# Will this change to a Trainium2 kernel pass its check?

The kernel runs 3 model parts in a row (mamba780, stable3, mt5d) on the 8 cores of one Trainium2 chip. It is written with Tile and Bass and kept as a source tree under src/, which a build step joins into one file. The check builds it, runs it in the instruction-level simulator with the race detector on, and compares the outputs with a reference. The source before the change passes.

## The change

~~~diff
--- a/src/schedule.py
+++ b/src/schedule.py
@@ -83,19 +83,21 @@
     cached.load_last()
     sm.row_parts(1, sc.out)
     mix.group_total(0)
+    mix.pairs(0, 8, 4, cached)
     sm.row_maximum(1, own, 2)
     sc.chunk()
     sc.chunk()
     sm.exponents(1, sc.out, 2)
     sm.row_parts(2, sc.out)
-    mix.pairs(0, 8, 4, cached)
+    mix.pairs(8, 8, 6, cached)
     sm.row_maximum(2, own, 2)
-    mix.pairs(8, 8, 6, cached)
     mix.group_total(1)
     handover = Handover(core, s)
     mix.pairs(16, 8, 3, cached)
     sm.exponents(2, sc.out, 2)
     new = sm.new_weights(own)
+    mix.open()
+    mix.fold(0, 16)
     mix.pairs(24, 8, 4, cached)
     t = mt5_plan.Weights(core, t_gains, handover.mem_side)
     out.load_near()
@@ -106,10 +108,9 @@
     t.load_o(1)
     t.load_cq()
     mix.group_total(2)
-    mix.begin(new, new_token.v)
-    mix.fold(0, 24)
+    mix.new_token(new, new_token.v)
     mix.pairs(32, 8, 6, cached)
-    mix.fold(24, 40)
+    mix.fold(16, 40)
     mix.finish(0, 40)
     mix.pairs(40, 4, 3, cached)
     mix.fold(40, 44)
--- a/src/stable3/values.py
+++ b/src/stable3/values.py
@@ -2,7 +2,7 @@
 from src.common.types import ACT, ALU, BF, F32, P
 from src.stable3 import config as c
 from src.stable3.softmax import GROUP
-FOLDS = 4
+FOLDS = 5
 class Mix:
     def __init__(self, core, w, tables, p):
         nc, t, parts = core.nc, w.late.tile, len(c.PARTS)
@@ -17,8 +17,11 @@
         bs = slice(g * GROUP, (g + 1) * GROUP)
         for s in range(c.SLO):
             self.add_total(self.total[:, :, bs], self.core.consts.ones[:], self.by_slo[:, s, :, bs])
-    def begin(self, new, v):
-        core, nc, t, parts = self.core, self.core.nc, self.w.late.tile, len(c.PARTS)
+    def open(self):
+        self.sums = self.core.arena.bank(0, [P, c.PAIRS, 2, c.HEADS], name="s_ops")
+        self.add = BankGroup(self.core.nc, c.HEADS + FOLDS * len(c.PARTS))
+    def new_token(self, new, v):
+        core, nc, t = self.core, self.core.nc, self.w.late.tile
         diag = t([c.B, c.HEADS, c.B], BF, name="s_pdiag")
         for n in range(c.HEADS):
             nc.vector.tensor_scalar(diag[:, n, :], core.consts.ident[: c.B, : c.B], new[:, n : n + 1], None, op0=ALU.mult)
@@ -27,8 +30,6 @@
         self.inverse = t([c.E, c.B, c.HEADS], F32, name="s_linv")
         nc.scalar.activation(self.inverse[:].rearrange("e b n -> e n b"), self.total[: c.E, :, :], ACT.Ln)
         nc.scalar.activation(self.inverse[:], self.inverse[:], ACT.Exp, scale=-1.0)
-        self.sums = core.arena.bank(0, [P, c.PAIRS, 2, c.HEADS], name="s_ops")
-        self.add = BankGroup(nc, c.HEADS + FOLDS * parts)
         by_b = self.sums[:].rearrange("e a b n -> e (a b) n")
         for n in range(c.HEADS):
             self.add(by_b[:, :, n], v[:, n * c.E : n * c.E + P], diag[:, n, :])
~~~

## Review

The change moves the opening of the PSUM sums and the first fold ahead of the new-token matmuls, and shifts two pairs batches earlier. Which statements surround these calls in src/schedule.py, and what else sits between the old and new places?

~~~text
$ cat -n src/schedule.py | sed -n '40,119p'
40	    kt.pump(CHUNK, banks=(1, 2, 3, 7))
41	    t_gains = t_gains.columns(core)
42	    tab = tables.Tables(core, s)
43	    folded.diagonals(1, by_act=False)
44	    Warmer(core, 6, "parts").run(3)
45	    y0 = m_out.finish()
46	    folded.tile(1)
47	    folded.tile(2)
48	    folded.rows()
49	    cached = stable_plan.Values(core)
50	    for i in (0, 2, 4):
51	        cached.load(i)
52	    xn = norm.normalized(core, s, y0)
53	    kt.pump(CHUNK, "aavav")
54	    h = norm.transposed(core, s, xn)
55	    kt.load_beside(3, after=1)
56	    folded.scale_singles()
57	    new_token = qkv.Turned(core, s, folded.ps)
58	    qkv.project(h, folded, 0, range(12))
59	    new_token.turn_queries()
60	    qkv.project(h, folded, 1, range(6))
61	    turned = new_token.queries()
62	    qkv.project(h, folded, 1, range(6, 12))
63	    spread = scores.spread_queries(core, s, tab, turned, kt)
64	    kt.load_beside(5, after=3)
65	    new_token.keys_and_values()
66	    out = stable_plan.Output(core)
67	    sc, sm = scores.CacheScores(core, s, kt, spread), softmax.Softmax(core, s)
68	    mix = values.Mix(core, s, tab, sm.p)
69	    sc.chunk()
70	    sc.chunk()
71	    cached.load_beside(1, kt.keys.raw[5])
72	    cached.load_beside(3, cached.tiles[0])
73	    own = new_token.own_scores()
74	    sm.row_parts(0, sc.out)
75	    kt.pump(4, "avav", kt.BESIDE)
76	    sm.row_maximum(0, own, 2)
77	    kt.pump(3, "ava", kt.BESIDE)
78	    sm.exponents(0, sc.out, 2)
79	    kt.pump(CHUNK, "vavav", kt.BESIDE)
80	    kt.pump(CHUNK, "avava", kt.BESIDE)
81	    sc.chunk()
82	    sc.chunk()
83	    cached.load_last()
84	    sm.row_parts(1, sc.out)
85	    mix.group_total(0)
86	    sm.row_maximum(1, own, 2)
87	    sc.chunk()
88	    sc.chunk()
89	    sm.exponents(1, sc.out, 2)
90	    sm.row_parts(2, sc.out)
91	    mix.pairs(0, 8, 4, cached)
92	    sm.row_maximum(2, own, 2)
93	    mix.pairs(8, 8, 6, cached)
94	    mix.group_total(1)
95	    handover = Handover(core, s)
96	    mix.pairs(16, 8, 3, cached)
97	    sm.exponents(2, sc.out, 2)
98	    new = sm.new_weights(own)
99	    mix.pairs(24, 8, 4, cached)
100	    t = mt5_plan.Weights(core, t_gains, handover.mem_side)
101	    out.load_near()
102	    t.load_memory()
103	    t.load_memory_weights()
104	    stream.depth = SHALLOW
105	    t.load_o(0)
106	    t.load_o(1)
107	    t.load_cq()
108	    mix.group_total(2)
109	    mix.begin(new, new_token.v)
110	    mix.fold(0, 24)
111	    mix.pairs(32, 8, 6, cached)
112	    mix.fold(24, 40)
113	    mix.finish(0, 40)
114	    mix.pairs(40, 4, 3, cached)
115	    mix.fold(40, 44)
116	    mix.pairs(44, 4, 4, cached)
117	    mix.fold(44, 48)
118	    mixes = handover.mixes(mix.finish(40, 48))
119	    t.load_qkv(mix.out)
~~~

The lines show pairs(0, 8, 4) at line 91 after the exponents of group 1, and mix.begin at 109 just before the first fold at 110. How do Mix.pairs, fold, finish and begin use the sums bank and BankGroup in src/stable3/values.py?

~~~text
$ cat -n src/stable3/values.py | sed -n '1,80p'
1	from src.common.matmul import BankGroup
2	from src.common.types import ACT, ALU, BF, F32, P
3	from src.stable3 import config as c
4	from src.stable3.softmax import GROUP
5	FOLDS = 4
6	class Mix:
7	    def __init__(self, core, w, tables, p):
8	        nc, t, parts = core.nc, w.late.tile, len(c.PARTS)
9	        self.core, self.tables, self.w = core, tables, w
10	        self.by_pair = p[:].rearrange("p n (a c) -> p a c n", c=c.COMBOS)
11	        self.by_slo = p[:].rearrange("p n (b s) -> p s n b", s=c.SLO)
12	        self.total = core.arena.bank(5, [P, c.HEADS, c.B], name="s_lps")
13	        self.add_total = BankGroup(nc, c.SLO * c.PAIRS * 2 // GROUP + c.HEADS)
14	        self.folded = core.arena.over("s_qspread", [P, c.PAIRS, parts, c.HEADS], BF, name="s_pv")
15	        self.out = t([c.E, c.B, c.HEADS], BF, name="s_mix")
16	    def group_total(self, g):
17	        bs = slice(g * GROUP, (g + 1) * GROUP)
18	        for s in range(c.SLO):
19	            self.add_total(self.total[:, :, bs], self.core.consts.ones[:], self.by_slo[:, s, :, bs])
20	    def begin(self, new, v):
21	        core, nc, t, parts = self.core, self.core.nc, self.w.late.tile, len(c.PARTS)
22	        diag = t([c.B, c.HEADS, c.B], BF, name="s_pdiag")
23	        for n in range(c.HEADS):
24	            nc.vector.tensor_scalar(diag[:, n, :], core.consts.ident[: c.B, : c.B], new[:, n : n + 1], None, op0=ALU.mult)
25	        for n in range(c.HEADS):
26	            self.add_total(self.total[:, n, :], core.consts.ones[: c.B, :], diag[:, n, :])
27	        self.inverse = t([c.E, c.B, c.HEADS], F32, name="s_linv")
28	        nc.scalar.activation(self.inverse[:].rearrange("e b n -> e n b"), self.total[: c.E, :, :], ACT.Ln)
29	        nc.scalar.activation(self.inverse[:], self.inverse[:], ACT.Exp, scale=-1.0)
30	        self.sums = core.arena.bank(0, [P, c.PAIRS, 2, c.HEADS], name="s_ops")
31	        self.add = BankGroup(nc, c.HEADS + FOLDS * parts)
32	        by_b = self.sums[:].rearrange("e a b n -> e (a b) n")
33	        for n in range(c.HEADS):
34	            self.add(by_b[:, :, n], v[:, n * c.E : n * c.E + P], diag[:, n, :])
35	    def pairs(self, first, count, bank, values):
36	        core, nc, parts = self.core, self.core.nc, len(c.PARTS)
37	        ps = core.arena.bank(bank, [P, count, parts, c.HEADS], name=f"s_pvps{first}")
38	        add = BankGroup(nc, count * c.BLOCKS)
39	        for j in range(count):
40	            for k in range(c.BLOCKS):
41	                combos = c.combos(k)
42	                add(
43	                    ps[:, j, c.FIRST_PART[k] : c.FIRST_PART[k + 1], :],
44	                    values.block(first + j, k),
45	                    self.by_pair[:, first + j, combos[0] : combos[-1] + 1, :],
46	                )
47	        mask = self.tables.holds[:].unsqueeze(1).unsqueeze(3).to_broadcast([P, count, parts, c.HEADS])
48	        nc.vector.tensor_tensor(self.folded[:, first : first + count, :, :], ps[:], mask, op=ALU.mult)
49	    def fold(self, first, last):
50	        pairs = slice(first, last)
51	        for part, (k, combo) in enumerate(c.PARTS):
52	            self.add(self.sums[:, pairs, combo // c.SLO, :], self.tables.fold[:, k, :], self.folded[:, pairs, part, :])
53	    def finish(self, first, last):
54	        bs = slice(2 * first, 2 * last)
55	        by_b = self.sums[:].rearrange("e a b n -> e (a b) n")
56	        self.core.nc.vector.tensor_tensor(self.out[:, bs, :], by_b[: c.E, bs, :], self.inverse[:, bs, :], op=ALU.mult)
57	        return self.out
~~~

Mix.begin opened sums in bank 0 and BankGroup with a declared count; folded lies over s_qspread, and pairs writes it. The four folds in the new order are 0-16, 16-40, 40-44 and 44-48, while FOLDS becomes 5. What other code in src/ touches banks, BankGroup, FOLDS or s_qspread?

~~~text
$ grep -rnE 'arena\.(bank|over)|BankGroup|FOLDS|qspread|\.fold\(' src
src/stable3/norm.py:28:        ps = core.arena.bank(bank, [P, blocks, P], BF, name=f"s_xt{bank}")
src/stable3/values.py:1:from src.common.matmul import BankGroup
src/stable3/values.py:5:FOLDS = 4
src/stable3/values.py:12:        self.total = core.arena.bank(5, [P, c.HEADS, c.B], name="s_lps")
src/stable3/values.py:13:        self.add_total = BankGroup(nc, c.SLO * c.PAIRS * 2 // GROUP + c.HEADS)
src/stable3/values.py:14:        self.folded = core.arena.over("s_qspread", [P, c.PAIRS, parts, c.HEADS], BF, name="s_pv")
src/stable3/values.py:30:        self.sums = core.arena.bank(0, [P, c.PAIRS, 2, c.HEADS], name="s_ops")
src/stable3/values.py:31:        self.add = BankGroup(nc, c.HEADS + FOLDS * parts)
src/stable3/values.py:37:        ps = core.arena.bank(bank, [P, count, parts, c.HEADS], name=f"s_pvps{first}")
src/stable3/values.py:38:        add = BankGroup(nc, count * c.BLOCKS)
src/stable3/tables.py:23:        ps = core.arena.bank(1, [P, c.BLOCKS, c.E], BF, name="s_tableps")
src/stable3/fold.py:1:from src.common.matmul import BankGroup
src/stable3/fold.py:21:        nc, bank, self.spare = self.core.nc, self.core.arena.bank, spare
src/stable3/fold.py:24:        self.halves = [BankGroup(nc, BLOCKS + c.KX) for _ in range(2)]
src/stable3/fold.py:25:        self.bias = BankGroup(nc, c.KD * BLOCKS)
src/stable3/fold.py:44:        ps = self.core.arena.bank(PAIRS[self.turn % 2], [P, 2, 512], name=f"s_foldps{k}")
src/stable3/scores.py:1:from src.common.matmul import BankGroup
src/stable3/scores.py:8:    out = w.small.tile([P, len(c.PARTS), c.HEADS, c.PAIRS], BF, name="s_qspread")
src/stable3/scores.py:12:        ps = core.arena.bank(3 - k % 2, [P, c.HEADS, c.PAIRS, 2], name=f"s_qsps{k}")
src/stable3/scores.py:31:            self.ps = self.core.arena.bank((2, 6, 7)[bank], [P, PAIRS_A_BANK, c.COMBOS, c.HEADS], name=f"s_sps{bank}")
src/stable3/scores.py:32:            self.add = BankGroup(self.core.nc, PAIRS_A_BANK * c.BLOCKS)
src/stable3/softmax.py:21:        ps = self.core.arena.bank(bank, [c.B, c.HEADS, c.SHI], name=f"s_maxps{g}")
src/stable3/softmax.py:29:        ps = core.arena.bank(bank, [P, GROUP], BF, name=f"s_maxrow{g}")
src/stable3/qkv.py:31:        ps = self.core.arena.bank(2, [c.E, c.HEADS, c.B], BF, name="s_qtps")
src/stable3/oproj.py:11:    ps = core.arena.bank(5, [P, c.NEAR], name="s_nearps")
src/stable3/oproj.py:23:            self.ps = self.core.arena.bank(0, [P, c.FAR], name="s_farps")
src/stable3/keys.py:24:        return self.core.arena.bank(b, [P, PER_BANK, P], BF, name=f"s_kt{self.done}bank{b}")
src/mamba780/mix.py:7:    ps = core.arena.bank(6, [P, c.T], name="m_linkps")
src/mamba780/mix.py:14:    ps = core.arena.bank(2, [P, c.VB, P], BF, name="m_valps")
src/mamba780/mix.py:25:    ps = core.arena.bank(3, [P, c.VB, c.T], name="m_mixps")
src/mamba780/mix.py:43:    total = core.arena.bank(2, [P, 1], name="m_sqps")
src/mamba780/inproj.py:2:from src.common.matmul import BankGroup
src/mamba780/inproj.py:33:        self.ps = core.arena.bank(bank, [P, blocks, c.T], F32, name=name)
src/mamba780/inproj.py:34:        self.add = BankGroup(core.nc, blocks * c.KD)
src/mamba780/decay.py:8:    ps = core.arena.bank(6, [P, c.HEADS], F32, name="m_dtps")
src/mamba780/vectors.py:23:        ps = core.arena.bank(7, [P, c.HEADS, c.KD], BF, name="m_wdtps")
src/mamba780/conv.py:24:    ps = core.arena.bank(bank, [P, len(blocks), c.T], name=f"m_conv{bank}")
src/mamba780/outproj.py:20:            ps = core.arena.bank(4 + b, [P, PER_BANK], name=f"m_yps{b}")
src/mamba780/outproj.py:35:        ps = core.arena.bank(1, [P, c.COLS], name="m_ysum")
src/schedule.py:110:    mix.fold(0, 24)
(66 lines in all)
~~~

The grep showed s_qspread made at src/stable3/scores.py line 8 and score banks 2, 6 and 7 at line 31. When do the chunks read spread, and in which banks do they write?

~~~text
$ cat -n src/stable3/scores.py | sed -n '1,65p'
1	from src.common.matmul import BankGroup
2	from src.common.types import ACT, ALU, BF, F32, P
3	from src.stable3 import config as c
4	PAIRS_A_BANK = 16
5	PAIRS_A_CHUNK = 8
6	def spread_queries(core, w, tables, turned, kt):
7	    nc = core.nc
8	    out = w.small.tile([P, len(c.PARTS), c.HEADS, c.PAIRS], BF, name="s_qspread")
9	    for k in range(c.BLOCKS):
10	        if k > 1:
11	            kt.pump(1, "a")
12	        ps = core.arena.bank(3 - k % 2, [P, c.HEADS, c.PAIRS, 2], name=f"s_qsps{k}")
13	        nc.tensor.matmul(ps[:], lhsT=tables.spread_block(k), rhs=turned[:], start=True, stop=True)
14	        for part in range(c.FIRST_PART[k], c.FIRST_PART[k + 1]):
15	            src = ps[:, :, :, c.PARTS[part][1] // c.SLO]
16	            mask = tables.holds[:, part : part + 1]
17	            if part % 3 == 0:
18	                nc.scalar.activation(out[:, part, :, :], src, ACT.Copy, scale=mask)
19	            else:
20	                nc.vector.tensor_scalar(out[:, part, :, :], src, mask, None, op0=ALU.mult)
21	    return out
22	class CacheScores:
23	    def __init__(self, core, w, kt, queries):
24	        self.core, self.kt, self.queries = core, kt, queries
25	        self.out = w.small.tile([P, c.B * c.SLO], F32, name="s_s")
26	        self.chunks = 0
27	    def chunk(self):
28	        pairs = range(self.chunks * PAIRS_A_CHUNK, (self.chunks + 1) * PAIRS_A_CHUNK)
29	        bank = pairs[0] // PAIRS_A_BANK
30	        if pairs[0] % PAIRS_A_BANK == 0:
31	            self.ps = self.core.arena.bank((2, 6, 7)[bank], [P, PAIRS_A_BANK, c.COMBOS, c.HEADS], name=f"s_sps{bank}")
32	            self.add = BankGroup(self.core.nc, PAIRS_A_BANK * c.BLOCKS)
33	        for pair in pairs:
34	            for k in range(c.BLOCKS):
35	                combos = c.combos(k)
36	                self.add(
37	                    self.ps[:, pair % PAIRS_A_BANK, combos[0] : combos[-1] + 1, :],
38	                    self.kt.block(pair, k),
39	                    self.queries[:, c.FIRST_PART[k] : c.FIRST_PART[k + 1], :, pair],
40	                )
41	        self.chunks += 1
42	        if pairs[-1] % PAIRS_A_BANK == PAIRS_A_BANK - 1:
43	            self._own_heads(bank)
44	    def _own_heads(self, bank):
45	        nc = self.core.nc
46	        flat = self.ps[:].rearrange("p a c n -> p (a c) n")
47	        cols = slice(bank * PAIRS_A_BANK * c.COMBOS, (bank + 1) * PAIRS_A_BANK * c.COMBOS)
48	        for n in range(c.HEADS):
49	            rows = slice(n * c.SHI, (n + 1) * c.SHI)
50	            (nc.vector.tensor_copy if n % 2 else nc.scalar.copy)(self.out[rows, cols], flat[rows, :, n])
~~~

Folded s_pv is placed over s_qspread, chunks read queries at src/stable3/scores.py lines 36 to 40, and two chunks come after the moved pairs(0, 8, 4). Which docs pages describe placed tiles, overlap and release order in Tile?

~~~text
$ grep -rnE 'offset=|overlap|releas|deadlock' docs
(library or docs, not printed)
~~~

The chunk code was shown but not the code of what stands between the moved pairs and the last chunks. What do row_parts, row_maximum and exponents in src/stable3/softmax.py issue on which engine?

~~~text
$ cat -n src/stable3/softmax.py | sed -n '1,65p'
1	from src.common.transpose import transpose
2	from src.common.types import ACT, ALU, AX, BF, F32, P
3	from src.stable3 import config as c
4	GROUP = 32
5	class Softmax:
6	    def __init__(self, core, w):
7	        t = w.small.tile
8	        self.core = core
9	        self.p = t([P, c.HEADS, c.B * c.SLO], BF, name="s_p")
10	        core.nc.gpsimd.memset(self.p[:], 0.0)
11	        self.flat = t([P, c.B * c.SLO], BF, name="s_exp")
12	        self.part = t([P, c.B], BF, name="s_pmax")
13	        self.top = t([c.B, c.HEADS], BF, name="s_max")
14	        self.wide = t([c.B, c.HEADS, c.SHI], BF, name="s_maxwide")
15	        self.new = t([c.B, c.HEADS], F32, name="s_pnew")
16	    def row_parts(self, g, s):
17	        by_b = self._by_b(g, s)
18	        self.core.nc.vector.tensor_reduce(self.part[:, self._bs(g)], by_b, axis=AX.X, op=ALU.max)
19	    def row_maximum(self, g, own, bank):
20	        nc, bs = self.core.nc, self._bs(g)
21	        ps = self.core.arena.bank(bank, [c.B, c.HEADS, c.SHI], name=f"s_maxps{g}")
22	        flat = ps[bs, :, :].rearrange("b n s -> b (n s)")
23	        nc.tensor.matmul(flat, lhsT=self.part[:, bs], rhs=self.core.consts.ident[:], start=True, stop=True)
24	        nc.vector.tensor_reduce(self.top[bs, :], ps[bs, :, :], axis=AX.X, op=ALU.max)
25	        nc.vector.tensor_tensor(self.top[bs, :], self.top[bs, :], own[bs, :], op=ALU.max)
26	        nc.vector.tensor_copy(self.wide[bs, :, :], self.top[bs, :].unsqueeze(2).to_broadcast([GROUP, c.HEADS, c.SHI]))
27	    def exponents(self, g, s, bank):
28	        core, nc, bs = self.core, self.core.nc, self._bs(g)
29	        ps = core.arena.bank(bank, [P, GROUP], BF, name=f"s_maxrow{g}")
30	        nc.tensor.transpose(ps[:], self.wide[bs, :, :].rearrange("b n s -> b (n s)"), core.consts.ident[bs, bs])
31	        by_b, cols = self._by_b(g, s), self._cols(g)
32	        nc.vector.tensor_tensor(by_b, by_b, ps[:].unsqueeze(2).to_broadcast([P, GROUP, c.SLO]), op=ALU.subtract)
33	        nc.scalar.activation(self.flat[:, cols], s[:, cols], ACT.Exp, scale=c.SCALE)
34	        for n in range(c.HEADS):
35	            rows = slice(n * c.SHI, (n + 1) * c.SHI)
36	            nc.vector.tensor_copy(self.p[rows, n, cols], self.flat[rows, cols])
37	    def _bs(self, g):
38	        return slice(g * GROUP, (g + 1) * GROUP)
39	    def _cols(self, g):
40	        return slice(g * GROUP * c.SLO, (g + 1) * GROUP * c.SLO)
41	    def _by_b(self, g, s):
42	        return s[:, self._cols(g)].rearrange("p (b s) -> p b s", s=c.SLO)
43	    def new_weights(self, own):
44	        nc, new = self.core.nc, self.new
45	        nc.vector.tensor_tensor(new[:], own[:], self.top[:], op=ALU.subtract)
46	        nc.scalar.activation(new[:], new[:], ACT.Exp, scale=c.SCALE)
47	        return new
~~~

row_maximum in src/stable3/softmax.py lines 20 to 26 has a PE matmul in bank 2 and DVE work, and the docs grep named 02-tile.md line 48 on tile offsets. What does that page say of overlap, of overwriting while old readers follow, and of errors?

~~~text
$ cat -n docs/trainium-docs/programming-models/02-tile.md | sed -n '25,85p'
(library or docs, not printed)
~~~

The page 02-tile.md line 48 says that a placed tile's first write waits for the last use of the earlier tile on its bytes, so the mask multiply likely waits for the final chunk. Which scheduling mode, priority or other tile users does src/ set?

~~~text
$ grep -rnE 'manual_schedule|schedul|priority|TileContext|tile_pool|psum_pool|sbuf_pool|reuse_waits|skip_group_check' src
src/main.py:1:from src import schedule
src/main.py:32:    with tc.sbuf_pool(name="arena", bufs=1) as sbuf, tc.psum_pool(name="banks", bufs=1) as psum:
src/main.py:35:        with tc.manual_schedule():
src/main.py:36:            schedule.run(core)
src/common/matmul.py:6:        return self.nc.tensor.matmul(out, lhsT=lhsT, rhs=rhs, start=first, stop=self.done == self.total, skip_group_check=True)
~~~

src/main.py line 35 puts the whole schedule in manual_schedule. The PE stream from the moved pairs to the last chunk must not wait for DVE work behind the mask multiply. Which banks and copies do the key pumps in src/stable3/keys.py use, and which tiles do chunks read as kt.block?

~~~text
$ cat -n src/stable3/keys.py | sed -n '1,75p'
1	from src.common.transpose import transpose
2	from src.common.types import BF, P
3	from src.stable3 import config as c
4	from src.stable3 import plan
5	PER_BANK = 8
6	CHUNK_BLOCKS = plan.CHUNK // 2 * c.BLOCKS
7	UNITS = c.PAIRS * c.BLOCKS // PER_BANK
8	PER_CHUNK = CHUNK_BLOCKS // PER_BANK
9	class Transposer:
10	    BEFORE, BESIDE = (0, 1, 6, 7), (0, 1, 3, 4)
11	    def __init__(self, core):
12	        self.core, self.keys = core, plan.Keys(core)
13	        self.done, self.chunks = 0, []
14	        self.load, self.load_beside = self.keys.load, self.keys.load_beside
15	    def block(self, pair, k):
16	        i = pair * c.BLOCKS + k
17	        assert i < self.done * PER_BANK, "this block has not been transposed"
18	        return self.chunks[i // CHUNK_BLOCKS][:, i % CHUNK_BLOCKS, :]
19	    def pump(self, units, engines="vavav", banks=BEFORE):
20	        for n in range(min(units, UNITS - self.done)):
21	            self._step(self.done, engines[n % len(engines)], banks[self.done % len(banks)])
22	            self.done += 1
23	    def _bank(self, b):
24	        return self.core.arena.bank(b, [P, PER_BANK, P], BF, name=f"s_kt{self.done}bank{b}")
25	    def _step(self, unit, engine, bank):
26	        ps = self._bank(bank)
27	        self._fill(unit)(ps)
28	        self._empty(unit)(self.core.nc.scalar if engine == "a" else self.core.nc.vector, ps)
29	    def _fill(self, unit):
30	        chunk, at = divmod(unit * PER_BANK, CHUNK_BLOCKS)
31	        if at == 0:
32	            self.chunks.append(self.keys.transposed_chunk(chunk))
33	        flat = self.keys.raw[chunk][:].rearrange("p b f -> p (b f)")
34	        def fill(ps):
35	            for j in range(PER_BANK):
36	                last = transpose(self.core, ps[:, j, :], flat[:, (at + j) * P : (at + j + 1) * P])
37	            return last
38	        return fill
39	    def _empty(self, unit):
40	        chunk, at = divmod(unit * PER_BANK, CHUNK_BLOCKS)
41	        dst = self.chunks[chunk][:, at : at + PER_BANK, :]
42	        scalar = self.core.nc.scalar
43	        return lambda engine, ps: (engine.copy if engine is scalar else engine.tensor_copy)(dst, ps[:])
~~~

BankGroup sets stop only at its total (src/common/matmul.py line 6). The stop flag never comes in the new order if 5 folds are declared against 4 folds in the schedule. How does the simulator treat stop, start and a read of a bank whose group is still open?

~~~text
$ grep -rnE '(stop|start)_(tensor|flag|group)|stop=|\bstop\b.*(psum|group|bank|matmul)|(psum|group|bank|matmul).*\bstop\b' docs/trainium-docs
(library or docs, not printed)
~~~

The grep pointed to 02-psum.md lines 109 to 169, where stop closes a group in the simulator. What does the page say of an unclosed group, of skip_group_check and of the quadrant that start covers?

~~~text
$ cat -n docs/trainium-docs/memories/02-psum.md | sed -n '100,178p'
(library or docs, not printed)
~~~

The fold stationary decides which partitions the first start covers, and the grep in src/ showed only the tables bank at line 23. What shape and contents does src/stable3/tables.py give to fold, and do its columns cover all partitions of sums?

~~~text
$ cat -n src/stable3/tables.py | sed -n '1,60p'
1	from src.common.transpose import transpose
2	from src.common.types import ALU, BF, F32, P
3	from src.stable3 import config as c
4	class Tables:
5	    def __init__(self, core, w):
6	        nc, ident, small = core.nc, core.consts.ident, w.small
7	        grid = small.tile([P, c.BLOCKS, c.COMBOS], F32, name="s_grid")
8	        nc.gpsimd.memset(grid[:], 1.0)
9	        steps = [[P, c.BLOCKS], [-c.E, c.COMBOS]]
10	        nc.gpsimd.affine_select(out=grid[:], in_=grid[:], pattern=steps, compare_op=ALU.is_ge, fill=0.0, base=0, channel_multiplier=1)
11	        steps = [[-P, c.BLOCKS], [c.E, c.COMBOS]]
12	        nc.gpsimd.affine_select(
13	            out=grid[:], in_=grid[:], pattern=steps, compare_op=ALU.is_ge, fill=0.0, base=c.E - 1, channel_multiplier=-1
14	        )
15	        self.holds = small.tile([P, len(c.PARTS)], F32, name="s_holds")
16	        for k in range(c.BLOCKS):
17	            combos = c.combos(k)
18	            nc.gpsimd.tensor_copy(self.holds[:, c.FIRST_PART[k] : c.FIRST_PART[k + 1]], grid[:, k, combos[0] : combos[-1] + 1])
19	        self.spread = small.tile([c.E, c.COMBOS, c.E], BF, name="s_spread")
20	        nc.gpsimd.tensor_copy(self.spread[:], ident[: c.E, : c.E].unsqueeze(1).to_broadcast([c.E, c.COMBOS, c.E]))
21	        self.fold = small.tile([P, c.BLOCKS, P], BF, name="s_fold")
22	        nc.gpsimd.memset(self.fold[:], 0.0)
23	        ps = core.arena.bank(1, [P, c.BLOCKS, c.E], BF, name="s_tableps")
24	        for k in range(c.BLOCKS):
25	            transpose(core, ps[:, k, :], self.spread_block(k))
26	        nc.scalar.copy(self.fold[:, :, : c.E], ps[:])
27	    def spread_block(self, k):
28	        return self.spread[:].rearrange("e c f -> e (c f)")[:, k * P : (k + 1) * P]
~~~

Pages 02-psum.md 166 to 169 say skip_group_check matmuls open no group, and fold is P wide, so the missing stop leaves no group open. The body of mt5_plan.Weights was not read. Does the changed kernel pass the check?

## Verdict

1. The change moves two pairs batches ahead, opens bank 0 after new_weights, folds pairs 0-16 before the new-token matmuls, and sets FOLDS to 5 although four folds remain.
2. Weightiest risk: s_pv lies over s_qspread (values.py 14), and two chunks still read it (scores.py 39). Before, the first mask multiply on DVE followed them in written order. Now 02-tile.md line 48 makes its first write wait for the last chunk on PE.
3. Between them PE has the row_maximum(1) matmul, whose part comes from row_parts(1), written earlier on DVE, and the chunks, whose keys were pumped at schedule.py 75-80. Bank 7's earlier tiles are likely emptied by then. PE needs no DVE work behind the multiply, so no cycle is seen.
4. Pairs 0-15 need group 0 of p, done at line 78.
5. Banks: 4 was used by the pumps, 6 by s_sps1, whose copies at line 82 come earlier.
6. Start clears bank 0 on all quadrants, because s_fold is P wide (tables.py 21). Later matmuls add or overwrite by bit (02-psum.md 166), so the order does not matter.
7. The missing stop is harmless: skip_group_check matmuls open no group (02-psum.md 169).
8. Open: mt5_plan was not read. Result: passes.

Forecast: passes.

## The check

~~~text
tile_stack_mamba780_stable3_mt5d.py: 45 modules, 1855 lines
Relative error of output 0 in the simulator: 4.538e-03
Relative error of output 1 in the simulator: 5.551e-03
Relative error of output 2 in the simulator: 8.184e-03
1 passed
~~~

## What the pass rests on

The check passed with three outputs inside tolerance. What the pass did not show is that safety rests on PE reaching both chunks before work that depends on later DVE steps. Does moving exponents of group 1 ahead of the two chunks stop the build?

The mask multiply of pairs 0-7 is the first write of s_pv over s_qspread and waits on DVE for the last chunk on PE. Safety rests on the PE order: both chunks stand ahead of the transpose in exponents(1). That transpose reads wide, which DVE writes behind the multiply. With exponents(1) ahead of the chunks, PE waits for DVE and DVE waits for PE's later chunks, so Tile's scheduler should stop at the build with a deadlock.

~~~diff
--- a/src/schedule.py
+++ b/src/schedule.py
@@ -85,9 +85,9 @@
     mix.group_total(0)
     mix.pairs(0, 8, 4, cached)
     sm.row_maximum(1, own, 2)
+    sm.exponents(1, sc.out, 2)
     sc.chunk()
     sc.chunk()
-    sm.exponents(1, sc.out, 2)
     sm.row_parts(2, sc.out)
     mix.pairs(8, 8, 6, cached)
     sm.row_maximum(2, own, 2)
~~~

A deadlock at the build is likely: Tile's scheduler should report that the multiply's tile s_pv waits for the release of s_qspread.

~~~text
tile_stack_mamba780_stable3_mt5d.py: 45 modules, 1855 lines
E   concourse.bass_interp.DeadlockException: Deadlock detected!
E   Tile t_cv_1964 (needed by I-1965, InstMemset from src/handover.py:20) is waiting for a slot of tag 'offset=81920 bytes=7744 bufs=1 align_bytes=32' of pool 'arena' (bufs=1); live tiles on the bytes of that tag's free slots: s_v16_1089.
E   Tile s_pv_1367 (needed by I-1806, InstTensorTensor from src/stable3/values.py:49) is waiting for a slot of tag 'offset=173856 bytes=4608 bufs=1 align_bytes=32' of pool 'arena' (bufs=1); all of that tag's slots are held by s_qspread_1279.
E   If the tiles on a line above must be live at the same time, raise bufs= for their tag or give some of them another tag.
E   If tiles on the same bytes must be live at the same time, give one of them other bytes, for example with offset= or a larger ring window.
Core 0 deadlocked waiting for tile slot t_cv_1964 (space=SB, bytes=991232, tag=Some("offset=81920 bytes=7744 bufs=1 align_bytes=32_arena_95")) in I-1965
Core 0 deadlocked waiting for tile slot s_pv_1367 (space=SB, bytes=589824, tag=Some("offset=173856 bytes=4608 bufs=1 align_bytes=32_arena_95")) in I-1806
(cores stuck: [0]; every core's waits and its program are in check.log)
1 failed
~~~

## Why

In src/stable3/values.py the tile s_pv is placed over s_qspread, which the last two chunks in src/schedule.py still read. In the changed kernel both chunks stand ahead of exponents(1), whose PE transpose reads wide, written on DVE behind the first mask multiply into s_pv; this kernel passed. The second run moved only exponents(1) ahead of the chunks, and Tile's scheduler stopped the build: the multiply's s_pv waited for a slot held by s_qspread. The printed lines name neither the transpose nor wide, so that link of the cycle rests on the source order. The runs do not isolate the early opening of bank 0 or the missing stop. In these runs the build deadlocked with exponents(1) between the early multiply and the last two chunks, and held with both chunks ahead of exponents(1).

Read before the verdict: src/schedule.py:40-119, src/stable3/values.py:1-80, src/stable3/scores.py:1-65, src/stable3/softmax.py:1-65, docs/trainium-docs/programming-models/02-tile.md:25-85, src/stable3/keys.py:1-75, docs/trainium-docs/memories/02-psum.md:100-178, src/stable3/tables.py:1-60.
